# Will this change to a Trainium2 kernel pass its check?

The kernel runs 3 model parts in a row (pythia1b, helium, granmoe) on the 8 cores of one Trainium2 chip. It is written with Tile and Bass and kept as a source tree under src/, which a build step joins into one file. The check builds it, runs it in the instruction-level simulator with the race detector on, and compares the outputs with a reference. The source before the change passes.

## The change

~~~diff
--- a/src/pythia1b/norm.py
+++ b/src/pythia1b/norm.py
@@ -50,10 +50,13 @@
     halves = [scale_on_dve(k, 2, h, m) for h in range(2)]
     warm.fill(k, s, 44)
     for i, marks, readers in ((0, scaled[:1] * 2, (act, act)), (1, scaled[1:] * 2, (dve, dve)), (2, halves, (dve, act))):
+        if i == 2:
+            for vectors in k.vectors:
+                vectors.turn(s)
         for h in range(2):
             turn(k, s, i, h, marks[h], readers[h])
         if i != 1:
-            warm.fill(k, s, (12, 0, 16)[i])
+            warm.fill(k, s, (12, 0, 10)[i])
     s.frees(halves[1], p.stats, p.mv)
     s.frees(scaled[1], p.mv)
 
--- a/src/pythia1b/project.py
+++ b/src/pythia1b/project.py
@@ -32,13 +32,7 @@
 def emit(k):
     p = k.py
     with Section(k) as s:
-        there = k.vectors[0].turn(s)
-        wait(k.nc.vector, there)
-        wait(k.nc.scalar, there)
         ready = [affine(k, p.ha, "pythia1b_g_a", "pythia1b_b_a", c, k.nc.scalar if c % 3 == 2 else k.nc.vector) for c in range(K)]
-        there = k.vectors[1].turn(s)
-        wait(k.nc.vector, there)
-        wait(k.nc.scalar, there)
         for c in range(K):
             hm = affine(k, p.hm, "pythia1b_g_m", "pythia1b_b_m", c)
         _, k0 = side(k, s, "k", 0, ready)
~~~

## Review

The change moves two calls of turn on k.vectors from src/pythia1b/project.py to src/pythia1b/norm.py and drops four waits. What does norm.py do before and after the changed lines, and which engines run there?

~~~text
$ cat -n src/pythia1b/norm.py | sed -n '1,80p'
1	from src.common import evacuate, transpose, warm
2	from src.common.names import ACT, ALU, P
3	from src.common.order import wait
4	def chunk(k, i, c):
5	    wait(k.nc.vector, k.mark["x", i])
6	    k.mark["stats"] = k.dve.up(k.nc.vector.bn_stats(out=k.py.stats[:, i, c, :], in_=k.py.x[i][:, 512 * c:512 * c + 512]))
7	def root(k, i):
8	    nc, p = k.nc, k.py
9	    m = k.dve.up(nc.vector.bn_aggr(out=p.mv[:, i, 0:2], in_=p.stats[:, i]), after=k.mark["stats"])
10	    wait(nc.scalar, m)
11	    return k.act.up(nc.scalar.activation(out=p.mv[:, i, 2:3], in_=p.mv[:, i, 1:2], func=ACT.Sqrt, bias=k.use(k.eps)[:, 1:2], scale=1.0))
12	def factors(k, i, m):
13	    nc, p = k.nc, k.py
14	    wait(nc.vector, m)
15	    m = k.dve.up(nc.vector.reciprocal(out=p.mv[:, i, 3:4], in_=p.mv[:, i, 2:3]))
16	    if i == 2:
17	        return m
18	    return k.dve.up(nc.vector.scalar_tensor_tensor(out=p.mv[:, i, 4:5], in0=p.mv[:, i, 0:1], scalar=-1.0, in1=p.mv[:, i, 3:4], op0=ALU.mult, op1=ALU.mult), after=m)
19	def scale_on_act(k, i, m):
20	    nc, p = k.nc, k.py
21	    wait(nc.scalar, m)
22	    return k.act.up(nc.scalar.activation(out=p.x[i][:], in_=p.x[i][:], func=ACT.Identity, bias=p.mv[:, i, 4:5], scale=p.mv[:, i, 3:4]))
23	def turn(k, s, i, h, m, reader):
24	    nc, p = k.nc, k.py
25	    bank = k.banks.next(s)
26	    first = lambda c: 512 * (2 * h + c // 4) + c % 4
27	    pairs = [(bank.b[:, c * P:(c + 1) * P], p.x[i][:, first(c):first(c) + 509:4]) for c in range(8)]
28	    done = transpose.into(k, bank, pairs, P, m)
29	    evacuate.copy(k, reader, bank, done, p.xt[:, 8 * h:8 * h + 8, i * P:(i + 1) * P], bank.b.rearrange("p (c t) -> p c t", c=8))
30	    s.frees(bank.free, p.xt)
31	    s.frees(done, p.x[i])
32	def scale_on_dve(k, i, h, m):
33	    nc, p = k.nc, k.py
34	    half = p.x[i][:, 1024 * h:1024 * h + 1024]
35	    return k.dve.up(nc.vector.tensor_scalar(out=half, in0=half, scalar1=p.mv[:, i, 0:1], scalar2=p.mv[:, i, 3:4], op0=ALU.subtract, op1=ALU.mult), after=m)
36	def emit(k, s):
37	    nc, p = k.nc, k.py
38	    act, dve = nc.scalar, nc.vector
39	    scaled = []
40	    for c in range(4):
41	        chunk(k, 0, c)
42	    m = root(k, 0)
43	    for i in (1, 2):
44	        chunk(k, i, 0)
45	        scaled.append(scale_on_act(k, i - 1, factors(k, i - 1, m)))
46	        for c in range(1, 4):
47	            chunk(k, i, c)
48	        m = root(k, i)
49	    m = factors(k, 2, m)
50	    halves = [scale_on_dve(k, 2, h, m) for h in range(2)]
51	    warm.fill(k, s, 44)
52	    for i, marks, readers in ((0, scaled[:1] * 2, (act, act)), (1, scaled[1:] * 2, (dve, dve)), (2, halves, (dve, act))):
53	        for h in range(2):
54	            turn(k, s, i, h, marks[h], readers[h])
55	        if i != 1:
56	            warm.fill(k, s, (12, 0, 16)[i])
57	    s.frees(halves[1], p.stats, p.mv)
58	    s.frees(scaled[1], p.mv)
~~~

Those lines show statistics and scaling on the vector and scalar engines, then three rounds of two turn calls, a bank for each call, with warm.fill before the first round, after it and after the last. Where is k.vectors made, and where is it used in src/?

~~~text
$ grep -rnE vectors src
src/schedule.py:36:        k.stream.batch(s, k.small[0], k.vectors[0].loads(), k.nc.scalar)
src/schedule.py:37:        small = k.vectors[1].loads() + load.angles(k) + granmoe_load.angles(k)
src/common/setup.py:3:from src.common.vectors import FIRST, SECOND, Vectors
src/common/setup.py:11:    k.vectors = [Vectors(k, 1024, FIRST, "a"), Vectors(k, 2304, SECOND, "b")]
src/common/setup.py:21:    v = k.vectors[0] if name in k.vectors[0].first else k.vectors[1]
src/common/setup.py:25:    v = k.vectors[0] if name in k.vectors[0].first else k.vectors[1]
src/pythia1b/project.py:35:        there = k.vectors[0].turn(s)
src/pythia1b/project.py:39:        there = k.vectors[1].turn(s)
~~~

The grep listed two Vectors objects made in src/common/setup.py line 11, loads issued in src/schedule.py and both turn calls in src/pythia1b/project.py. What does Vectors.turn wait for, write and return?

~~~text
$ cat -n src/common/vectors.py | sed -n '1,80p'
1	from src.common import evacuate, transpose
2	from src.common.names import BF, F32, P
3	FIRST = [("pythia1b_g_a", 16), ("pythia1b_b_a", 16), ("pythia1b_g_m", 16), ("pythia1b_b_m", 16)]
4	SECOND = [("pythia1b_b_q", 2), ("pythia1b_b_k", 2), ("pythia1b_b_v", 2), ("pythia1b_b_up", 8), ("pythia1b_b_o", 2),
5	          ("pythia1b_b_down", 2), ("helium_g_m", 16), ("granmoe_g_a", 8)]
6	class Vectors:
7	    def __init__(self, k, at, names, set_name):
8	        place = k.arena.place
9	        self.k, self.names = k, names
10	        self.count = sum(n for _, n in names)
11	        self.quad = names is FIRST
12	        shape = [self.count // 4, 4 * P] if self.quad else [self.count, P]
13	        self.rows = place("part" if self.quad else "const", 0 if self.quad else at, "rows_" + set_name, shape, BF, (0, 1))
14	        self.cols = place("const", at + 256, "cols_" + set_name, [P, self.count], F32, (0, 11))
15	        self.first, row = {}, 0
16	        for name, n in names:
17	            self.first[name] = row
18	            row += n
19	    def loads(self):
20	        f = 4 if self.quad else 1
21	        rows = lambda name, n: self.rows[self.first[name] // f:(self.first[name] + n) // f, :]
22	        return [(self.rows, rows(name, n), self.k.ins[name][:].rearrange("(k p) -> k p", p=f * P)) for name, n in self.names]
23	    def turn(self, s):
24	        k, n = self.k, self.count
25	        bank = k.banks.next(s)
26	        if self.quad:
27	            r = n // 4
28	            done = transpose.into(k, bank, [(bank.b[:, r * b:r * (b + 1)], self.rows[:, b:4 * P:4]) for b in range(4)], r)
29	            out, in_ = self.cols[:].rearrange("p (r b) -> p b r", b=4), bank.b[:, 0:n].rearrange("p (b r) -> p b r", b=4)
30	        else:
31	            done = transpose.into(k, bank, [(bank.b[:, 0:n], self.rows[:])], n)
32	            out, in_ = self.cols[:], bank.b[:, 0:n]
33	        there = evacuate.copy(k, k.nc.vector, bank, done, out, in_)
34	        s.frees(done, self.rows)
35	        s.frees(there, self.cols)
36	        return there
~~~

The grep listed lines 36 and 37 of src/schedule.py as the loads of both vectors. In what order does the schedule emit norm, project and the other phases, and what lies between them?

~~~text
$ cat -n src/schedule.py | sed -n '1,80p'
1	from src.common import rows, setup, warm
2	from src.common.exchange import Exchange
3	from src.common.kernel import Kernel
4	from src.common.names import ACT, ENG
5	from src.common.order import Section, wait
6	from src.granmoe import keys, load as granmoe_load, mix as granmoe_mix, norm as granmoe_norm, output, project as granmoe_project
7	from src.granmoe import rotation, scores as granmoe_scores
8	from src.granmoe.plan import Plan as GranmoePlan
9	from src.helium import down as helium_down, fold as helium_fold, gate, load as helium_load, norm as helium_norm
10	from src.helium.plan import Plan as HeliumPlan
11	from src.pythia1b import down, fold, load, mix, norm, project, scores, tables, up
12	from src.pythia1b.config import EARLY, LATE
13	from src.pythia1b.plan import Plan as PythiaPlan
14	EVEN, ODD = range(0, 16, 2), range(1, 16, 2)
15	def run(tc, ins, outs):
16	    k = Kernel(tc, ins, outs)
17	    setup.place(k)
18	    k.py, k.he, k.gr = PythiaPlan(k), HeliumPlan(k), GranmoePlan(k)
19	    targets = [*k.py.recv[LATE], *k.py.recv[EARLY], *k.py.y, k.he.last_recv, k.he.recv, k.gr.recv, k.he.rows, k.py.rows[EARLY]]
20	    with tc.manual_schedule():
21	        k.nc.gpsimd.memset(k.gr.recv[:], 0.0)
22	        k.x = Exchange(k, [t[:] for t in targets] + [k.py.late_rows[:, :, :, :]], 16)
23	        first_rows(k)
24	        attention_and_late_rows(k)
25	        late_exchange(k)
26	        helium(k)
27	        granmoe(k)
28	        ends(k)
29	        k.x.close()
30	    k.arena.close()
31	def first_rows(k):
32	    weights = load.weights(k)
33	    setup.early(k)
34	    with Section(k) as s:
35	        load.rows(k, s)
36	        k.stream.batch(s, k.small[0], k.vectors[0].loads(), k.nc.scalar)
37	        small = k.vectors[1].loads() + load.angles(k) + granmoe_load.angles(k)
38	        k.stream.batch(s, k.small[1], small[:4], k.nc.sync)
39	        k.stream.run(s, weights[:4])
40	        k.stream.batch(s, k.small[1], small[4:], k.nc.sync)
41	        s.frees((k.small[1], k.small[1].n), *(t for t, _, _ in small))
42	        k.stream.run(s, weights[4:])
43	        k.nc.scalar.preload_act_table(ACT.Sqrt)
44	        norm.emit(k, s)
45	    load.residual(k)
46	    project.emit(k)
47	    rotation.emit(k)
48	def attention_and_late_rows(k):
49	    p = k.py
50	    with Section(k) as s:
51	        k.stream.run(s, helium_load.gate_up(k, 0))
52	        scores.emit(k, s)
53	        up.tiles(k, s, LATE, (0, 1, 2))
54	        mix.turn(k, s, LATE)
55	        up.tiles(k, s, LATE, (3,))
56	        mix.values(k, s, LATE)
57	        up.tiles(k, s, LATE, (4,))
58	        mix.turn(k, s, EARLY)
59	        up.tiles(k, s, LATE, (5,))
60	        mix.values(k, s, EARLY)
61	        up.tiles(k, s, LATE, (6, 7))
62	        s.frees(k.mark["scores"], p.q, p.k)
63	    with Section(k) as s:
64	        tables.residual(k, s)
65	    for j, which in enumerate((EVEN, ODD)):
66	        with Section(k) as s:
67	            down.tiles(k, s, LATE, which)
68	        k.x.scatter_parts(p.recv[LATE][j][:], p.part[LATE][j][:])
69	def late_exchange(k):
70	    p = k.py
71	    with Section(k) as s:
72	        up.tiles(k, s, EARLY, (0, 1, 2))
73	        fold.tile(k, s, LATE, 0)
74	    k.x.gather_tiles(p.y[0][:], p.own[LATE][0][:])
75	    with Section(k) as s:
76	        up.tiles(k, s, EARLY, (3,))
77	        fold.tile(k, s, LATE, 1)
78	    k.x.gather_tiles(p.y[1][:], p.own[LATE][1][:])
79	    with Section(k) as s:
80	        up.tiles(k, s, EARLY, (4, 5))
~~~

Vectors.turn takes a bank, transposes rows into it and copies on the vector engine; emit in project.py waits for that copy, and the change drops those waits. Open hazards: rows read before their loads land, affine reading cols before the copy lands, and bank reuse shifted by two. Where are Section, wait, frees and into defined?

~~~text
$ grep -rnE '^class |def (wait|frees|use|into|copy|next|up|fill|batch|run|col|close|place)\b' src/common
src/common/evacuate.py:3:def copy(k, engine, bank, ready, out, in_):
src/common/transpose.py:2:def into(k, bank, pairs, rows, *marks):
src/common/warm.py:3:def fill(k, s, n):
src/common/arena.py:15:class Arena:
src/common/arena.py:26:    def close(self):
src/common/arena.py:28:    def place(self, region, at, name, shape, dtype, phases):
src/common/banks.py:2:class Bank:
src/common/banks.py:8:class Banks:
src/common/banks.py:12:    def next(self, section):
src/common/stream.py:3:class Stream:
src/common/stream.py:17:    def batch(self, s, count, loads, queue):
src/common/stream.py:22:    def run(self, s, loads):
src/common/order.py:1:class Count:
src/common/order.py:7:    def up(self, inst, after=None, by=1):
src/common/order.py:13:def wait(engine, *marks):
src/common/order.py:21:class Section:
src/common/order.py:33:    def frees(self, mark, *tensors):
src/common/setup.py:4:def place(k):
src/common/vectors.py:6:class Vectors:
src/common/exchange.py:5:class Exchange:
src/common/exchange.py:11:    def close(self):
src/common/kernel.py:6:class Kernel:
src/common/kernel.py:17:    def col(self, name, i):
src/common/kernel.py:19:    def use(self, constant):
~~~

The grep listed wait, Count and Section in src/common/order.py. When does a wait attach, and does a Section release frees and publish its marks only at its end?

~~~text
$ cat -n src/common/order.py | sed -n '1,60p'
1	class Count:
2	    def __init__(self, tc, name):
3	        self.name, self.sem = name, tc.alloc_semaphore(name)
4	        self.n = 0
5	        self.entry = 0
6	        self.seen = {}
7	    def up(self, inst, after=None, by=1):
8	        if after is not None and after[1] > after[0].entry:
9	            inst.wait_op(after[0].sem, after[1] - after[0].entry, "sem-ge")
10	        inst.then_inc(self.sem, by)
11	        self.n += by
12	        return self, self.n
13	def wait(engine, *marks):
14	    for mark in marks:
15	        if mark is None:
16	            continue
17	        count, value = mark
18	        if value > count.entry and value > count.seen.get(engine, 0):
19	            engine.wait_ge(count.sem, value - count.entry)
20	            count.seen[engine] = value
21	class Section:
22	    def __init__(self, k):
23	        self.k, self.done, self.last, self.constants = k, {}, {}, {}
24	    def __enter__(self):
25	        for count in self.k.counts:
26	            count.entry = count.n
27	            count.seen = {}
28	        self.guard = self.k.tc.tile_critical(done=self.done)
29	        self.guard.__enter__()
30	        self.banks = {}
31	        self.k.section = self
32	        return self
33	    def frees(self, mark, *tensors):
34	        count, value = mark
35	        assert value > count.entry, "a mark from before this section"
36	        for t in tensors:
37	            before = self.last.get((t.name, count.name))
38	            self.last[t.name, count.name] = (count, max(value, before[1] if before else 0), t)
39	    def __exit__(self, *exc):
40	        if exc[0] is None:
41	            for bank in self.banks.values():
42	                if bank.free is not None and bank.free[1] > bank.free[0].entry:
43	                    self.frees(bank.free, bank.tensor)
44	            for count, value, t in self.last.values():
45	                self.done.setdefault((count.sem, value - count.entry), []).append(t[:])
46	            for count in self.k.counts:
47	                if count.n > count.entry:
48	                    self.done.setdefault((count.sem, count.n - count.entry), [])
49	            if self.done:
50	                self.done[next(iter(self.done))].extend(t[:] for t in self.constants.values())
51	            self.k.section = None
52	        return self.guard.__exit__(*exc)
~~~

In order.py a wait is skipped when its value is at or below the count's entry; the done map pairs semaphores with freed tensors at Section exit. That leaves cross-Section order to tile_critical. What does Stream.batch increment, and does it leave a mark that a later reader of rows must wait for?

~~~text
$ cat -n src/common/stream.py | sed -n '1,60p'
1	from src.common.order import Count, wait
2	LANES = 8
3	class Stream:
4	    def __init__(self, k):
5	        self.nc = k.nc
6	        self.lanes = [Count(k.tc, f"lane{i}") for i in range(LANES)]
7	        self.last = [None] * LANES
8	        self.turn = 0
9	    def load(self, s, tensor, dst, src, queue=None):
10	        i = self.turn % LANES
11	        self.turn += 1
12	        queue = queue or self.nc.sync
13	        wait(queue, self.last[i])
14	        self.last[i] = self.lanes[i].up(queue.dma_start(out=dst, in_=src), by=16)
15	        s.frees(self.last[i], tensor)
16	        return self.last[i]
17	    def batch(self, s, count, loads, queue):
18	        for _, dst, src in loads:
19	            mark = count.up(queue.dma_start(out=dst, in_=src), by=16)
20	        s.frees(mark, *(tensor for tensor, _, _ in loads))
21	        return mark
22	    def run(self, s, loads):
23	        for tensor, dst, src in loads:
24	            self.load(s, tensor, dst, src)
~~~

Stream.batch raises its count by 16 per load and returns a mark that lines 36 and 38 of schedule.py do not keep; Vectors.turn passes no mark to transpose.into. Does transpose.into wait on anything other than the marks it is given and the bank?

~~~text
$ cat -n src/common/transpose.py | sed -n '1,30p'
1	from src.common.order import wait
2	def into(k, bank, pairs, rows, *marks):
3	    nc = k.nc
4	    wait(nc.tensor, bank.free, *marks)
5	    for out, in_ in pairs:
6	        inst = nc.tensor.transpose(out, in_, k.use(k.ident)[0:rows, 0:rows])
7	    return k.pe.up(inst)
~~~

transpose.into waits for bank.free and the passed marks, and Vectors.turn passes none, so inside first_rows nothing printed orders the PE read of rows after the small loads. Section opens its body with tile_critical. Which page in docs/ describes the waits inside that body and the meaning of done?

~~~text
$ grep -rnE 'tile_critical|uninitiali|unwritten' docs
(library or docs, not printed)
~~~

The grep pointed to docs/trainium-docs/programming-models/02-tile.md, lines 86 to 140 among others, where line 118 has Tile put no waits between the instructions of the body. Do these lines also settle how a body with done starts, and which accesses the entry waits for?

~~~text
$ cat -n docs/trainium-docs/programming-models/02-tile.md | sed -n '114,165p'
(library or docs, not printed)
~~~

Line 118 of 02-tile.md says Tile adds no waits between body instructions, and the waits that line 153 gives a body with done are for earlier work, or for later code that depends on a listed tile; so rows loaded and read in one Section lack a wait so far. The two extra banks go through evacuate.copy after the transposes, and that copy runs on the vector engine. Which mark does evacuate.copy wait for, and does it set bank.free for the next user of the bank?

~~~text
$ cat -n src/common/evacuate.py | sed -n '1,40p'
1	from src.common.names import ACT, ALU
2	from src.common.order import wait
3	def copy(k, engine, bank, ready, out, in_):
4	    wait(engine, ready)
5	    if engine is k.nc.scalar:
6	        bank.free = k.act.up(engine.copy(out=out, in_=in_))
7	    else:
8	        bank.free = k.dve.up(engine.tensor_copy(out=out, in_=in_))
9	    return bank.free
10	def add_column(k, engine, bank, ready, out, in_, column):
11	    wait(engine, ready)
12	    if engine is k.nc.scalar:
13	        bank.free = k.act.up(engine.activation(out=out, in_=in_, func=ACT.Identity, bias=column, scale=1.0))
14	    else:
15	        bank.free = k.dve.up(engine.tensor_scalar_add(out, in_, column))
16	    return bank.free
17	def add_tensor(k, bank, ready, out, in_, other, column=None):
18	    nc = k.nc
19	    wait(nc.vector, ready)
20	    if column is None:
21	        inst = nc.vector.tensor_tensor(out=out, in0=in_, in1=other, op=ALU.add)
22	    else:
23	        inst = nc.vector.scalar_tensor_tensor(out=out, in0=in_, scalar=column, in1=other, op0=ALU.add, op1=ALU.add)
24	    bank.free = k.dve.up(inst)
25	    return bank.free
26	def add_then_scale(k, bank, ready, out, in_, column, factor):
27	    wait(k.nc.vector, ready)
28	    bank.free = k.dve.up(k.nc.vector.tensor_scalar(out=out, in0=in_, scalar1=column, scalar2=factor, op0=ALU.add, op1=ALU.mult))
29	    return bank.free
~~~

evacuate.copy waits on the transpose mark and sets bank.free, and transpose.into waits on bank.free, so the ring shift holds on those lines. The missing wait on rows remains. Which lines of src/ name k.small at all?

~~~text
$ grep -rnE 'k\.small|self\.small|stream\.batch|\.counts\b|\.lanes\b' src
src/schedule.py:36:        k.stream.batch(s, k.small[0], k.vectors[0].loads(), k.nc.scalar)
src/schedule.py:38:        k.stream.batch(s, k.small[1], small[:4], k.nc.sync)
src/schedule.py:40:        k.stream.batch(s, k.small[1], small[4:], k.nc.sync)
src/schedule.py:41:        s.frees((k.small[1], k.small[1].n), *(t for t, _, _ in small))
src/common/stream.py:6:        self.lanes = [Count(k.tc, f"lane{i}") for i in range(LANES)]
src/common/stream.py:14:        self.last[i] = self.lanes[i].up(queue.dma_start(out=dst, in_=src), by=16)
src/common/order.py:25:        for count in self.k.counts:
src/common/order.py:46:            for count in self.k.counts:
src/common/kernel.py:13:        self.small = [Count(tc, f"small{i}") for i in range(5)]
src/common/kernel.py:14:        self.counts = [self.pe, self.act, self.dve, self.pool, *self.small, *self.stream.lanes]
src/pythia1b/load.py:7:        k.mark["x", i] = k.stream.batch(s, k.small[2 + i], [(p.x[i], p.x[i][:], x[i * P:(i + 1) * P, :])], k.nc.scalar)
~~~

That grep over the whole of src/ lists all uses of k.small: the marks of counts 0 and 1 go only into frees, and no line hands them to a wait. Open on the printed lines: whether the loads finish before the early read. Does the changed kernel end in a data race on the rows tensors, as the missing waits suggest?

## Verdict

1. The change moves both Vectors.turn calls from project.emit's Section into norm.emit, which runs inside the Section of first_rows (schedule.py 34-44). The rows loads start in that Section (36-40).
2. Before, reader and loads lay in different Sections. rows was freed under small0 or small1 (stream.py 20, schedule.py 41), so Tile added the wait (02-tile.md 153).
3. Now they share a tile_critical body, and within such a body Tile leaves the order of the instructions to the kernel's own waits (02-tile.md 118). transpose.py 4 waits for bank.free and passed marks; vectors.py 28 and 31 pass none. The complete k.small grep shows marks of counts 0 and 1 going only to frees. The x marks belong to counts 2 to 4, started earlier on the scalar queue (load.py 7, schedule.py 35), so they prove nothing about rows. This hazard likely fires.
4. Dropped waits on cols: the writer is freed at vectors.py 35, so Tile orders affine in the next Section. Closed.
5. Banks: transpose.py 4 waits for bank.free; evacuate.py 4 waits for the transposes. Closed.
6. Open: the loads likely land in time, so an unordered access is likelier than an unwritten read.

Forecast: data race.

## The check

~~~text
tile_stack_pythia1b_helium_granmoe.py: 49 modules, 1346 lines
E   concourse.bass_interp.WorkerRaceCondition: Worker process crashed during simulation: 1 (exit code 1), 2 (exit code 1), 3 (exit code 1), 4 (exit code 1), 5 (exit code 1), 6 (exit code 1), 7 (exit code 1), 8 (exit code 1)
E   Worker 1 raised bass_rust.RaceCondition: Single-core race (core 0)
E   READ(timed_kernel/rows_a_99) without proper synchronization with prior op WRITE(timed_kernel/rows_a_99) that updates small0 to 16, but this READ only waited on small0 >= 0. The prior op is SDMA packets on HWDGE queue of Activation (qActDynamicHW) engines 0,1,2,3 (#3 on engine 0).
E   Prior Instruction I-264 : ACT DMACopy out=[dt.bfloat16@timed_kernel/rows_a_99_set:[[512, 4], [1, 512]]] in=[dt.bfloat16@pythia1b_g_a_set:[[512, 4], [1, 512]]] queue=qActDynamicHW mode=Copy oob_is_err=True cce_op=AluOpType.bypass single_packet=False ant_dge_precooked=True  update:S[small0]+=16 layer=timed_kernel
E   Current Instruction I-453 :  PE Matmult out=[dt.bfloat16@bank6_set:[[1024, 128], [1, 16]]] in=[dt.bfloat16@timed_kernel/ident_94_set:[[128, 16], [1, 16]], dt.bfloat16@timed_kernel/rows_a_99_set:[[512, 16], [4, 128]]] start_tensor_calc=True stop_tensor_calc=True is_transpose=True tile_size=(32, 128) tile_position=(0, 0)  layer=timed_kernel
E   Prior WRITE AP: PhysicalAccessPattern(ap=[[512, 4], [1, 512]], offset=0, dtype=dt.bfloat16, dynamic_ap_info=None, memref='timed_kernel/rows_a_99', memsetref='timed_kernel/rows_a_99_set', shape_register=None, bass_ap=None)
E   Current READ AP: PhysicalAccessPattern(ap=[[512, 16], [4, 128]], offset=0, dtype=dt.bfloat16, dynamic_ap_info=None, memref='timed_kernel/rows_a_99', memsetref='timed_kernel/rows_a_99_set', shape_register=None, bass_ap=None)
E   Shadow view of prior WRITE:27
E   Shadow view of current READ:176
E   Prior Instruction Traceback:
E     File "test_sim_stack_pythia1b_helium_granmoe.py", line 1161, in test_tile_stack_pythia1b_helium_granmoe
E       _rtest()
E     File "test_sim_stack_pythia1b_helium_granmoe.py", line 867, in test_tile_stack_pythia1b_helium_granmoe
E       _ret = tile_stack_pythia1b_helium_granmoe_kernel(tc, ins, outs)
E     File "src/main.py:15, in tile_stack_pythia1b_helium_granmoe_kernel
E       schedule__run(tc, ins, outs)
E     File "src/schedule.py:23, in schedule__run
E       schedule__first_rows(k)
E     File "src/schedule.py:36, in schedule__first_rows
E       k.stream.batch(s, k.small[0], k.vectors[0].loads(), k.nc.scalar)
E     File "src/common/stream.py:19, in batch
E       mark = count.up(queue.dma_start(out=dst, in_=src), by=16)
E   Current Instruction Traceback:
E     File "test_sim_stack_pythia1b_helium_granmoe.py", line 1161, in test_tile_stack_pythia1b_helium_granmoe
E       _rtest()
E     File "test_sim_stack_pythia1b_helium_granmoe.py", line 867, in test_tile_stack_pythia1b_helium_granmoe
E       _ret = tile_stack_pythia1b_helium_granmoe_kernel(tc, ins, outs)
E     File "src/main.py:15, in tile_stack_pythia1b_helium_granmoe_kernel
E       schedule__run(tc, ins, outs)
E     File "src/schedule.py:23, in schedule__run
E       schedule__first_rows(k)
E     File "src/schedule.py:44, in schedule__first_rows
E       pythia1b_norm__emit(k, s)
E     File "src/pythia1b/norm.py:55, in pythia1b_norm__emit
E       vectors.turn(s)
E     File "src/common/vectors.py:28, in turn
E       done = common_transpose__into(k, bank, [(bank.b[:, r * b:r * (b + 1)], self.rows[:, b:4 * common_names__P:4]) for b in range(4)], r)
E     File "src/common/transpose.py:6, in common_transpose__into
E       inst = nc.tensor.transpose(out, in_, k.use(k.ident)[0:rows, 0:rows])
E   caused by RuntimeError: in instruction I-453: OpDebugInfo(OpDebugInfoData { op_name: None, tensorizer_id: None, filename: Some("tile_stack_pythia1b_helium_granmoe.py"), lineno: Some(225), bass_funcname: Some("common_transpose__into"), kernel_name: Some("test_tile_stack_pythia1b_helium_granmoe:timed_kernel"), 
E   (The other workers' errors are in this exception's `raised`, and on stderr.)
1 failed
~~~

## Finding the cause

The verdict was right: a RaceCondition on rows_a, where PE transpose I-453 waited on small0 only at 0. The loads of rows_b share small1 with angle loads, so a partial count could be met by other increments. What do the angle loads of granmoe start from, and do they wait?

~~~text
$ grep -rnE . src/granmoe/load.py
1:from src.common.names import P
2:from src.granmoe.config import K, TILES
3:def tiles(ap):
4:    return ap.rearrange("(k p) n -> p k n", p=P)
5:def angles(k):
6:    t = k.gr.angles
7:    return [(t, t[:, i, :], k.ins[name][0:1, :].to_broadcast([P, 32])) for i, name in enumerate(("granmoe_cos", "granmoe_sin"))]
8:def projections(k):
9:    p = k.gr
10:    return [(p.w_q, p.w_q[:], tiles(k.ins["granmoe_w_q"][:, :])),
11:            (p.w_kv, p.w_kv[:, :, 0:64], tiles(k.ins["granmoe_w_k"][:, :])),
12:            (p.w_kv, p.w_kv[:, :, 64:128], tiles(k.ins["granmoe_w_v"][:, :]))]
13:def cache(k, which):
14:    tensors = k.gr.keys if which == "k" else k.gr.v
15:    src = k.ins[f"granmoe_{which}_past"]
16:    return [(tensors[j], tensors[j][0:n], src[:, 0, P * j:P * j + n, :].rearrange("b p e -> p b e")) for j, n in TILES]
17:def output(k):
18:    p, w = k.gr, k.ins["granmoe_w_o"][:, :].rearrange("(g p) n -> p g n", p=64)
19:    return [(p.w_o, p.w_o[64 * h:64 * h + 64, :, :], w) for h in range(2)]
~~~

Those lines show two granmoe angle loads that only fetch from kernel inputs and name no mark to wait for; with src/pythia1b/load.py giving four, small1 carries 8+4+2=14 loads, or 224. Does a PE wait for each whole count, set before each turn in norm.py, cure the race and let the rest of the check pass?

The message names PE transpose I-453 (vectors.py 28, transpose.py 6) reading rows_a while the Activation-queue load I-264 (schedule.py 36, stream.py 19) raises small0; the read waited on small0 at 0. Vectors.turn passes no mark, and Tile adds no waits between the instructions of one Section's body. The added loop in norm.py line 55 put that read into the Section that starts the loads; in project.py a later Section let Tile add the wait. rows_b has the same gap with small1. small0 carries 4 loads, 64 in all. small1 carries 14 loads, 224 in all, and its loads may finish out of order, so a wait at 128 could be met by angle loads; the wait takes the whole count.

~~~diff
--- a/src/pythia1b/norm.py
+++ b/src/pythia1b/norm.py
@@ -51,7 +51,8 @@
     warm.fill(k, s, 44)
     for i, marks, readers in ((0, scaled[:1] * 2, (act, act)), (1, scaled[1:] * 2, (dve, dve)), (2, halves, (dve, act))):
         if i == 2:
-            for vectors in k.vectors:
+            for vectors, count in zip(k.vectors, k.small):
+                wait(nc.tensor, (count, count.n))
                 vectors.turn(s)
         for h in range(2):
             turn(k, s, i, h, marks[h], readers[h])
~~~

The check likely passes: the PE waits for small0 at 64 and small1 at 224 before its reads of rows_a and rows_b, and no load counted there waits for the PE. The cols copies stay ordered by the frees in vectors.py line 35, and the early turn and the shorter fill remain.

~~~text
tile_stack_pythia1b_helium_granmoe.py: 49 modules, 1347 lines
Relative error of output 0 in the simulator: 4.121e-03
Relative error of output 1 in the simulator: 4.896e-03
Relative error of output 2 in the simulator: 4.998e-03
1 passed
~~~

## Why

The change moved both Vectors.turn calls into norm.emit, inside the Section of first_rows (schedule.py) that starts the rows loads. Tile puts no waits between the instructions of a tile_critical body (02-tile.md, line 118), and turn passes no mark to transpose.into, so the PE's read of rows_a had no wait on small0 above 0. The run reported a RaceCondition: transpose I-453 against Activation-queue load I-264. With PE waits on the full counts of small0 and small1 before the turns, the check passed. The runs do not isolate the gap on rows_b: both waits went in together. In these runs the rows_a transpose raced in its loads' own Section without a wait on small0; the rows transposes held in a later Section, or after waits on both whole counts.

Read before the verdict: src/pythia1b/norm.py:1-80, src/common/vectors.py:1-80, src/schedule.py:1-80, src/common/order.py:1-60, src/common/stream.py:1-60, src/common/transpose.py:1-30, docs/trainium-docs/programming-models/02-tile.md:114-165, src/common/evacuate.py:1-40.
